# Will this change to a Trainium2 kernel pass its check?

The kernel runs 3 model parts in a row (sana, mpt1b, qwenmoe) on the 8 cores of one Trainium2 chip. It is written with Tile and Bass and kept as a source tree under src/, which a build step joins into one file. The check builds it, runs it in the instruction-level simulator with the race detector on, and compares the outputs with a reference. The source before the change passes.

## The change

~~~diff
--- a/src/common/stream.py
+++ b/src/common/stream.py
@@ -6,6 +6,8 @@
         self.tc, self.nc, self.turn, self.pool_turn = tc, tc.nc, 0, 0
         self.ring = [tc.alloc_semaphore(f"stream{i}") for i in range(RING)]
         self.pool_ring = [tc.alloc_semaphore(f"pool_stream{i}") for i in range(POOL_RING)]
+    def store(self, dst, src):
+        self.nc.sync.dma_start(out=dst, in_=src, max_dma_last_dim=SHORT)
     def load(self, tile, pairs, pool=(), queue=None, after=None, short=False):
         if short:
             pairs = [(dst[:, s], src[:, s]) for dst, src in pairs for s in range(dst.shape[1])]
--- a/src/mpt1b/order.py
+++ b/src/mpt1b/order.py
@@ -43,7 +43,7 @@
     live |= {"hid_m": {}, "hidT_m": {}, "part_m": {}, "y1_own": {}}
     live["recv_m"] = {i: mem.place("recv_m", [P, 8, cfg.OWN], BF16) for i in range(cfg.TILES)}
     live["y1"] = kit.nc.dram_tensor("y1_all", [cfg.TILES * P, cfg.WIDTH], BF16)
-    weights, rows_in, turn_rows, next_qkv, next_sums, load, next_turn, next_scores, next_values, next_project, next_finish = later
+    weights, rows_in, turn_rows, next_qkv, next_sums, load, next_turn, next_scores, next_values, next_project, next_residual, next_finish = later
     with kit.exchange.block("out", [*(x[:] for x in live["recv_m"].values()), live["y1"][:, :], *shared], 8):
         up.product(kit, 0, 0)
         up.product(kit, 0, 1)
@@ -55,6 +55,7 @@
         up.turn(kit, 1, 0)
         weights(kit, down.finish(kit, 0))
         output.send_tokens(kit)
+        first_output(kit)
         up.turn(kit, 1, 1)
         down.product(kit, 1, range(4))
         rows_in(kit)
@@ -63,7 +64,6 @@
         up.product(kit, 2, 1)
         next_qkv(kit)
         load(kit)
-        first_output(kit)
         up.turn(kit, 2, 0)
         down.finish(kit, 1)
         up.turn(kit, 2, 1)
@@ -75,6 +75,7 @@
         output.send(kit, (0, 1))
         next_values(kit)
         next_project(kit)
+        next_residual(kit)
         down.finish(kit, 2)
         output.send(kit, (2,))
         next_finish(kit)
--- a/src/mpt1b/output.py
+++ b/src/mpt1b/output.py
@@ -7,5 +7,5 @@
     every = kit.live["y1"]
     rows = slice(tiles[0] * P, (tiles[-1] + 1) * P)
     moves = lambda rank: [(every[i * P:(i + 1) * P, rank * cfg.OWN:(rank + 1) * cfg.OWN], kit.live["y1_own"][i][:]) for i in tiles]
-    kit.exchange.to_root(moves, lambda: kit.nc.sync.dma_start(out=kit.outs[1][rows, :], in_=every[rows, :]))
+    kit.exchange.to_root(moves, lambda: kit.stream.store(kit.outs[1][rows, :], every[rows, :]))
 
--- a/src/qwenmoe/project.py
+++ b/src/qwenmoe/project.py
@@ -11,16 +11,18 @@
         matmul.add_up(nc, bank[:b], [(live["mixT_q"][:, h * b:(h + 1) * b], live["wo_q"][:, h, at]) for h in (0, 1)])
         evac.copy(kit, part[:, at], bank[:b], "act" if c % 2 else "dve")
     kit.exchange.to_root(lambda rank: [(live["parts_q"][rank * b:(rank + 1) * b, :], part)])
+def residual(kit):
+    live = kit.live
+    live["sum_q"] = [kit.mem.bank("mm4", [P, 512])[:cfg.SEQS] for _ in range(4)]
+    for c, bank in enumerate(live["sum_q"]):
+        kit.nc.tensor.matmul(bank, lhsT=live["ident"][0:cfg.ROWS, 1:cfg.ROWS:2], rhs=live["x_q"][:, c * 512:(c + 1) * 512], start=True, stop=False)
 def finish(kit):
     kit.live["out_q"] = kit.mem.place("y2_q", [cfg.SEQS, cfg.WIDTH], BF16)
-    kit.live["sum_q"] = [kit.mem.bank("mm4", [P, 512])[:cfg.SEQS] for _ in range(4)]
     kit.exchange.on_root(lambda: add_up(kit), "PE", "Activation", "DVE", "SP")
 def add_up(kit):
     live = kit.live
-    terms = (live["ident"][0:cfg.ROWS, 1:cfg.ROWS:2], live["x_q"]), (live["pick"][:], live["parts_q"])
-    for first, (lhsT, rhs) in enumerate(terms):
-        for c, bank in enumerate(live["sum_q"]):
-            kit.nc.tensor.matmul(bank, lhsT=lhsT, rhs=rhs[:, c * 512:(c + 1) * 512], start=first == 0, stop=first == 1)
+    for c, bank in enumerate(live["sum_q"]):
+        kit.nc.tensor.matmul(bank, lhsT=live["pick"][:], rhs=live["parts_q"][:, c * 512:(c + 1) * 512], start=False, stop=True)
     for c, bank in enumerate(live["sum_q"]):
         at = slice(c * 512, (c + 1) * 512)
         evac.copy(kit, live["out_q"][:, at], bank, "act" if c % 2 else "dve")
--- a/src/sana/order.py
+++ b/src/sana/order.py
@@ -33,6 +33,8 @@
             own_columns = shares.own_columns(kit, ("g_m", "b_m"))
             shares.row_share(kit, "wup", "sana_w_mup", "sana_b_mup")
             next_load(kit)
+            for piece in (0, 1):
+                shares.down_share(kit, piece)
         if i > 0:
             keys.keys_values_out(kit, i - 1)
         keys.keys_values(kit, i)
@@ -59,9 +61,9 @@
             (mix.rows_of, a), (queries.turn, b), (queries.rows, c), (mix.send, a),
             (mix.rows_of, b), (queries.turn, c), (queries.rows, d), (mix.send, b),
             (mix.rows_of, c), (queries.turn, d), (mix.send, c), (mix.rows_of, d), (mix.send, d),
-            (project.residual, columns), (matmul.keep_clock, 8), (project.product, a), (project.product, b), (project.statistics, a), (project.product, c), (load_down, 0), (project.normalize, a), (project.statistics, b),
-            (project.product, d), (project.normalize, b), (matmul.keep_clock, 3), (mlp.up, a), (load_down, 1), (project.statistics, c), (project.normalize, c),
-            (mlp.up, b), (load_down, 2), (project.statistics, d), (project.normalize, d),
+            (project.residual, columns), (matmul.keep_clock, 8), (project.product, a), (project.product, b), (project.statistics, a), (project.product, c), (project.normalize, a), (project.statistics, b),
+            (project.product, d), (project.normalize, b), (matmul.keep_clock, 3), (mlp.up, a), (load_down, 2), (project.statistics, c), (project.normalize, c),
+            (mlp.up, b), (project.statistics, d), (project.normalize, d),
         ):
             stage(kit, i)
 def products(kit, next_shared, next_rows):
--- a/src/sana/output.py
+++ b/src/sana/output.py
@@ -9,5 +9,5 @@
             out.append((every[at, rank * cfg.MAIN:(rank + 1) * cfg.MAIN], mine[:, 0:cfg.MAIN]))
             out.append((every[at, most + rank * tail:most + (rank + 1) * tail], mine[:, cfg.MAIN:]))
         return out
-    kit.exchange.to_root(moves, lambda: kit.nc.sync.dma_start(out=kit.outs[0][:, :], in_=every[:, :]))
+    kit.exchange.to_root(moves, lambda: kit.stream.store(kit.outs[0][:, :], every[:, :]))
 
--- a/src/sana/shares.py
+++ b/src/sana/shares.py
@@ -55,6 +55,6 @@
     kit.stream.load(dst, *parts, after=after)
     kit.live.setdefault(name, {}).update({s: dst[:, s - first, :] for s in steps})
 PIECES = range(0, 6), range(6, 12), range(12, 18)
-def down_share(kit, piece, after):
+def down_share(kit, piece, after=None):
     row_share(kit, "wdn", "sana_w_mdown", "sana_b_mdown", PIECES[piece], after)
 
--- a/src/schedule.py
+++ b/src/schedule.py
@@ -20,7 +20,7 @@
     mpt_loads.mlp_down(kit, kit.live["turned"])
     shared = rows_in.begin(kit)
     kit.live["y0"] = y0 = kit.nc.dram_tensor("y0_all", [sana_config.ROWS, sana_config.WIDTH], BF16)
-    mpt.products(kit, [*shared, y0[:, :]], sana_output.send, (qwen_weights, rows_in.normalize, rows_in.turn, qkv.product, qkv.add_up, qwen_loads.output, qkv.turn, scores.run, values.run, project.run, project.finish))
+    mpt.products(kit, [*shared, y0[:, :]], sana_output.send, (qwen_weights, rows_in.normalize, rows_in.turn, qkv.product, qkv.add_up, qwen_loads.output, qkv.turn, scores.run, values.run, project.run, project.residual, project.finish))
 def qwen_weights(kit, after):
     qwen_loads.projections(kit, after)
     qwen_loads.cached(kit, "v")
~~~

## Review

The change loads wdn pieces 0 and 1 in first_half of src/sana/order.py without after, splits residual out of finish in src/qwenmoe/project.py, moves first_output, and adds stream.store with a DMA option. Which files make up src/?

~~~text
$ wc -l src/*
    1 src/NAME
  206 src/build.py
   61 src/common/arena.py
   17 src/common/consts.py
   19 src/common/evac.py
   40 src/common/exchange.py
   23 src/common/kit.py
   10 src/common/matmul.py
   19 src/common/norm.py
   20 src/common/pipeline.py
   27 src/common/rows.py
   17 src/common/softmax.py
   30 src/common/stream.py
    7 src/common/transpose.py
   30 src/common/vectors.py
   19 src/main.py
   12 src/mpt1b/bias.py
   10 src/mpt1b/config.py
   21 src/mpt1b/down.py
   17 src/mpt1b/ln_in.py
   36 src/mpt1b/loads.py
   80 src/mpt1b/order.py
   10 src/mpt1b/output.py
   10 src/mpt1b/plan.py
   16 src/mpt1b/project.py
   24 src/mpt1b/qkv.py
   12 src/mpt1b/scores.py
   16 src/mpt1b/up.py
   16 src/mpt1b/values.py
   11 src/qwenmoe/cache.py
   11 src/qwenmoe/config.py
   28 src/qwenmoe/loads.py
   10 src/qwenmoe/plan.py
   27 src/qwenmoe/project.py
   39 src/qwenmoe/qkv.py
   14 src/qwenmoe/rotary.py
   26 src/qwenmoe/rows_in.py
   12 src/qwenmoe/scores.py
   22 src/qwenmoe/values.py
    7 src/sana/blocks.py
   11 src/sana/config.py
   24 src/sana/keys.py
   23 src/sana/ln_in.py
   36 src/sana/loads.py
   20 src/sana/mix.py
   30 src/sana/mlp.py
   80 src/sana/order.py
   12 src/sana/output.py
    9 src/sana/plan.py
   23 src/sana/project.py
   17 src/sana/queries.py
   59 src/sana/shares.py
   14 src/sana/states.py
   26 src/schedule.py
 1417 total
~~~

The list shows 1417 lines of source, with src/common/stream.py at 30 lines. What are SHORT, RING and POOL_RING in src/common/stream.py, and how does load order its DMAs and semaphores?

~~~text
$ cat -n src/common/stream.py | sed -n '1,30p'
1	from concourse import mybir
2	RING, POOL_RING = 14, 6
3	SHORT = 1024
4	class Stream:
5	    def __init__(self, tc):
6	        self.tc, self.nc, self.turn, self.pool_turn = tc, tc.nc, 0, 0
7	        self.ring = [tc.alloc_semaphore(f"stream{i}") for i in range(RING)]
8	        self.pool_ring = [tc.alloc_semaphore(f"pool_stream{i}") for i in range(POOL_RING)]
9	    def load(self, tile, pairs, pool=(), queue=None, after=None, short=False):
10	        if short:
11	            pairs = [(dst[:, s], src[:, s]) for dst, src in pairs for s in range(dst.shape[1])]
12	        done = {}
13	        if pairs:
14	            sem = self.ring[self.turn % RING]
15	            self.turn += 1
16	            done[sem, 16 * len(pairs)] = [tile]
17	        if pool:
18	            pool_sem = self.pool_ring[self.pool_turn % POOL_RING]
19	            self.pool_turn += 1
20	            done[pool_sem, 16 * len(pool)] = [tile]
21	        with self.tc.tile_critical(name="load", done=done):
22	            if after is not None:
23	                info = mybir.DependencyInfo(mybir.DependencyClass.Sync, mybir.DependencyReason.DATA)
24	                self.tc.add_manual_dep(self.tc.active_crit_inst, after.ins.name, info, reason="load policy")
25	            for dst, src in pairs:
26	                more = {"max_dma_last_dim": SHORT} if short else {}
27	                (queue or self.nc.sync).dma_start(out=dst, in_=src, **more).then_inc(sem, 16)
28	            for dst, src in pool:
29	                with self.nc.allow_non_contiguous_dma("vectors of a few hundred values"):
30	                    self.nc.gpsimd.dma_start(out=dst, in_=src).then_inc(pool_sem, 16)
~~~

SHORT is 1024 at line 3, and load takes ring semaphores in program order of calls (lines 14 and 15), passing done to tile_critical and an optional manual dependency (lines 22 to 24). Which memory names do row_share pieces in src/sana/shares.py place?

~~~text
$ cat -n src/sana/shares.py | sed -n '1,59p'
1	from concourse.bass import ds
2	from src.common.kit import BF16, F32, P
3	from src.sana import config as cfg
4	MOST = 8 * cfg.MAIN
5	def own(ap, core, axis):
6	    main, tail = ds(core * cfg.MAIN, cfg.MAIN), ds(core * cfg.TAIL + MOST, cfg.TAIL)
7	    cut = (lambda at: ap[at]) if axis == 0 else (lambda at: ap[:, at])
8	    return [(slice(0, cfg.MAIN), cut(main)), (slice(cfg.MAIN, cfg.OWN), cut(tail))]
9	def both(kit, ap, axis):
10	    return own(ap, kit.sp_id, axis)[0], own(ap, kit.pool_id, axis)[1]
11	def own_columns(kit, names):
12	    raw, cols = kit.mem.place("own_raw", [P, len(names), 3], BF16), kit.mem.place("own_cols", [P, len(names), 3], F32)
13	    kit.nc.gpsimd.memset(raw[:], 0.0)
14	    pairs = []
15	    for k, name in enumerate(names):
16	        (_, main), (_, tail) = own(kit.ins[f"sana_{name}"], kit.pool_id, 0)
17	        pairs += [(raw[:, k, 0:2], main.rearrange("(j p) -> p j", j=2)), (raw[0:cfg.TAIL, k, 2:3], tail[:, None])]
18	        kit.live[name] = cols[:, k, :]
19	    kit.stream.load(raw, [], pairs)
20	    return lambda: kit.nc.vector.tensor_copy(out=cols[:], in_=raw[:])
21	def residuals(kit):
22	    live, mem, ins = kit.live, kit.mem, kit.ins
23	    live["xres"] = xres = mem.place("xres_s", [P, cfg.TILES, cfg.OWN], BF16)
24	    live["bo"] = bo = mem.place("bo_s", [P, cfg.OWN], BF16)
25	    sp, pool = ([(xres[:, :, at], x.rearrange("(t p) c -> p t c", p=P))] for at, x in both(kit, ins["sana_x"], 1))
26	    kit.stream.load(xres, sp, pool)
27	    sp, pool = ([(bo[:, at], x[None, :].to_broadcast([P, x.shape[0]]))] for at, x in both(kit, ins["sana_b_o"], 0))
28	    kit.stream.load(bo, sp, pool)
29	def mix_share(kit):
30	    kit.live["wo"] = wo = kit.mem.place("wo_s", [P, cfg.STEPS, cfg.OWN], BF16)
31	    parts = []
32	    for at, cols in both(kit, kit.ins["sana_w_o"], 1):
33	        rows = cols[0:7 * cfg.WIN, :].rearrange("(c q) n -> q c n", c=7)
34	        pairs = [(wo[:, j:14:2, at], rows[j * P:(j + 1) * P]) for j in (0, 1)]
35	        pairs.append((wo[64:P, 14, at], cols[cfg.LAST + 64:cfg.LAST + P, :]))
36	        pairs.append((wo[:, 15, at], cols[cfg.LAST + P:cfg.LAST + 2 * P, :]))
37	        parts.append(pairs)
38	    for pairs, (at, cols) in zip(parts, both(kit, kit.ins["sana_w_o"], 1)):
39	        for c in range(8):
40	            first = min(cfg.WIN * c, cfg.LAST) + 2 * P
41	            pairs.append((wo[16 * c:16 * c + 16, 16:18, at], cols[first:first + 32, :].rearrange("(p h) n -> p h n", h=2)))
42	    kit.stream.load(wo, *parts)
43	def row_share(kit, name, weight, bias, steps=range(cfg.STEPS), after=None):
44	    first, main = steps[0], range(steps[0], min(steps[-1] + 1, 16))
45	    dst = kit.mem.place(f"{name}_s", [P, len(steps), cfg.OWN], BF16)
46	    parts = []
47	    for at, cols in own(kit.ins[weight], kit.sp_id, 1) if after else both(kit, kit.ins[weight], 1):
48	        parts.append([(dst[:, 0:len(main), at], cols[main[0] * P:(main[-1] + 1) * P, :].rearrange("(s p) n -> p s n", p=P))])
49	        if steps[-1] == 17:
50	            parts[-1].append((dst[0:96, 16 - first:18 - first, at], cols[MOST:, :].rearrange("(q h) n -> q h n", h=2)))
51	    if steps[-1] == 17:
52	        parts[1] += [(dst[96:97, 16 - first, at], x[None, :]) for at, x in own(kit.ins[bias], kit.sp_id if after else kit.pool_id, 0)]
53	    if after:
54	        parts = [parts[0] + parts[1]]
55	    kit.stream.load(dst, *parts, after=after)
56	    kit.live.setdefault(name, {}).update({s: dst[:, s - first, :] for s in steps})
57	PIECES = range(0, 6), range(6, 12), range(12, 18)
58	def down_share(kit, piece, after):
59	    row_share(kit, "wdn", "sana_w_mdown", "sana_b_mdown", PIECES[piece], after)
~~~

What does src/common/arena.py do with a name handed to place or bank?

~~~text
$ cat -n src/common/arena.py | sed -n '1,61p'
1	from concourse import mybir
2	BYTES = {mybir.dt.float32: 4, mybir.dt.bfloat16: 2, mybir.dt.int32: 4}
3	TOTAL = 212858
4	SIZES = (
5	    ("const", 2048),
6	    ("small", 2048),
7	    ("outer", 30336),
8	    ("proj", 32896),
9	    ("up", 32768),
10	    ("early", 32768),
11	    ("acts", 58368),
12	    ("rows", 8128),
13	    ("turn", 12736),
14	)
15	COMMON = {
16	    "ident": ("const", 0, 256, 1), "mask": ("const", 256, 256, 1), "ones": ("const", 512, 256, 1), "rows": ("const", 768, 256, 1),
17	    "block_cols": ("const", 1024, 160, 1), "cols": ("const", 1184, 160, 1), "cols_raw": ("small", 1600, 96, 1), "spare": ("const", 1408, 4, 1), "power": ("const", 1376, 4, 1),
18	    "stats": ("small", 1696, 128, 2), "mv": ("small", 256, 32, 4), "rstd": ("small", 384, 32, 4), "spread": ("small", 512, 32, 4),
19	    "stat_own": ("small", 640, 32, 4), "stat_all": ("rows", 6784, 192, 7),
20	    "soft_top": ("small", 1344, 32, 2), "soft_sum": ("small", 1408, 32, 2), "soft_inv": ("small", 1472, 32, 2), "soft_kept": ("small", 1536, 32, 2),
21	    "x1": ("rows", 0, 1120, 4), "y0": ("rows", 4480, 576, 4),
22	    "calm": ("turn", 6144, 1024, 1), "turned": ("turn", 0, 768, 3), "normal": ("turn", 2304, 576, 3),
23	}
24	BANK = 2048
25	BANKS = {
26	    "k": (0, 2), "v": (2, 2), "q": (0, 2), "nd": (2, 2),
27	    "mm": (0, 3), "calm": (3, 1), "tr": (4, 4),
28	    "ab": (0, 2), "c": (2, 1), "pv": (3, 1), "s": (4, 2), "tr2": (6, 2),
29	    "mm4": (0, 4), "one": (4, 2), "keys": (6, 2),
30	}
31	class Arena:
32	    def __init__(self, ctx, tc, *plans):
33	        first, at = {}, 0
34	        for name, size in SIZES:
35	            first[name], at = at, at + size
36	        assert at <= TOTAL, at
37	        limit = dict(SIZES)
38	        self.spans = {}
39	        for plan in (COMMON, *plans):
40	            for name, (region, offset, size, slots) in plan.items():
41	                assert name not in self.spans and offset + (-(-size // 32) * 32) * slots <= limit[region], name
42	                self.spans[name] = (first[region] + offset, size, slots)
43	        self.pool = ctx.enter_context(tc.sbuf_pool(name="arena", bufs=1))
44	        self.psum = ctx.enter_context(tc.psum_pool(name="banks", bufs=1))
45	    def place(self, name, shape, dtype):
46	        at, size, slots = self.spans[name]
47	        need = BYTES[dtype]
48	        for n in shape[1:]:
49	            need *= n
50	        assert need <= size, (name, need, size)
51	        return self.pool.tile(list(shape), dtype, name=name, tag=name, offset=at, bufs=slots)
52	    def bank(self, kind, shape, dtype=mybir.dt.float32):
53	        first, slots = BANKS[kind]
54	        whole = self.psum.tile([128, BANK // BYTES[dtype]], dtype, name=kind, tag=kind, offset=first * BANK, bufs=slots)
55	        return shaped(whole, shape)
56	def shaped(whole, shape):
57	    n = 1
58	    for x in shape[1:]:
59	        n *= x
60	    part = whole[:shape[0], 0:n]
61	    return part if len(shape) == 2 else part.rearrange("p (a b) -> p a b", b=shape[2])
~~~

Which entries does the sana plan hold, with names, offsets and sizes?

~~~text
$ grep -rnE . src/sana/plan.py
1:SPANS = {
2:    "wo_s": ("outer", 0, 10080, 1), "wup_s": ("outer", 10112, 10080, 1), "wdn_s": ("outer", 20224, 3360, 3),
3:    "wkv_s": ("early", 0, 6912, 3), "wq_s": ("early", 20736, 3456, 3), "h2all_s": ("up", 0, 18432, 1),
4:    "x_s": ("acts", 0, 4480, 4), "mixall_s": ("acts", 0, 18432, 1),
5:    "hT_s": ("acts", 18432, 18432, 1), "hidall_s": ("acts", 18432, 18432, 1),
6:    "k_s": ("acts", 36864, 2304, 1), "v_s": ("acts", 39168, 2304, 1), "xres_s": ("acts", 41472, 2240, 1), "bo_s": ("acts", 43712, 576, 1),
7:    "state_s": ("acts", 44288, 832, 1), "q_s": ("acts", 45120, 576, 3), "qT_s": ("acts", 46848, 768, 3), "mixed_s": ("acts", 49152, 576, 3),
8:    "own_raw": ("small", 1952, 32, 1), "own_cols": ("const", 1536, 32, 1), "hid": ("turn", 4032, 576, 3), "den_s": ("turn", 5760, 64, 3), "xb_s": ("turn", 8192, 4480, 1),
9:}
~~~

Which entries does the qwenmoe plan hold, and which of them could meet the wdn pieces?

~~~text
$ grep -rnE . src/qwenmoe/plan.py
1:SPANS = {
2:    "wqkv_q": ("outer", 0, 24576, 1), "diag_q": ("outer", 24576, 2048, 1), "brow_q": ("outer", 26624, 1536, 1), "turn_q": ("outer", 28160, 256, 1),
3:    "v_q": ("proj", 0, 8192, 2), "kT_q": ("acts", 36864, 16448, 1), "k_q": ("early", 0, 8192, 2), "wo_q": ("up", 0, 8192, 1),
4:    "parts_q": ("proj", 28672, 4096, 1), "x_q": ("acts", 8192, 4096, 1),
5:    "pick": ("const", 1504, 32, 1), "mixT_q": ("const", 1600, 64, 1), "vT_q": ("const", 1664, 128, 1), "new_q": ("const", 1792, 128, 1), "gather": ("const", 1920, 64, 1),
6:    "h_q": ("turn", 0, 4096, 1), "qkv_part": ("turn", 0, 1536, 1), "part_q": ("turn", 0, 4096, 1),
7:    "y2_q": ("turn", 4096, 4096, 1), "turn_b": ("turn", 4096, 1024, 1), "hT_q": ("turn", 8192, 1024, 1),
8:    "qe_q": ("turn", 8192, 514, 1), "qp_q": ("turn", 8768, 514, 1), "vrow_q": ("turn", 9312, 512, 1), "turned_q": ("turn", 9824, 1024, 1),
9:    "turn_a": ("turn", 10848, 1024, 1), "own_q": ("turn", 11872, 256, 1), "pT_q": ("turn", 12128, 512, 1),
10:}
~~~

Which entries does the mpt1b plan hold, and which could meet the wdn pieces?

~~~text
$ grep -rnE . src/mpt1b/plan.py
1:SPANS = {
2:    "wqkv_m": ("proj", 0, 24576, 1), "wo_m": ("proj", 24576, 8192, 1), "wdn_m": ("early", 0, 8192, 4), "wup_m": ("up", 0, 8192, 4),
3:    "slope": ("const", 1440, 8, 1), "slope_raw": ("const", 1472, 4, 1),
4:    "kT_m": ("outer", 10112, 1536, 1), "v_m": ("outer", 11648, 1536, 1), "qk_m": ("outer", 13184, 1024, 2),
5:    "qT_m": ("outer", 15232, 512, 2), "mixed_m": ("outer", 16256, 512, 2),
6:    "s_m": ("outer", 20224, 1536, 2), "soft_e": ("outer", 23296, 768, 2), "soft_p": ("outer", 24832, 768, 2), "pT_m": ("outer", 26368, 768, 2),
7:    "gap": ("outer", 27904, 1536, 1), "y1": ("outer", 28416, 512, 3),
8:    "hT_m": ("early", 18432, 12288, 1), "mixall_m": ("acts", 0, 12288, 1), "h2all_m": ("acts", 12288, 4096, 3), "alibi": ("acts", 55296, 3072, 1),
9:    "hid_m": ("acts", 24576, 1024, 4), "hidT_m": ("acts", 28672, 1024, 6), "part_m": ("acts", 0, 4096, 2), "recv_m": ("proj", 16384, 4096, 3),
10:}
~~~

The plans put wdn_s at outer 20224 with 3 slots of 3360 bytes, beside wqkv_q, diag_q, brow_q, turn_q and s_m, soft_e, soft_p, pT_m, gap and y1 in outer. Hazards: outer bytes shared by wdn_s; two added pool_ring loads wrapping 6 semaphores; PSUM banks mm4 held from residual to finish. In src/mpt1b/order.py, where does first_output come?

~~~text
$ cat -n src/mpt1b/order.py | sed -n '1,80p'
1	from src.common import evac
2	from src.common.kit import ACT, BF16, F32, P
3	from src.mpt1b import bias, config as cfg, down, output, project, qkv, scores, up, values
4	HALF = range(0, 8), range(8, 16)
5	def attention(kit, fill):
6	    live, mem = kit.live, kit.mem
7	    live["mix_m"] = mix = mem.place("mixall_m", [P, cfg.TILES, cfg.STEPS, P], BF16)
8	    live["h2_m"] = h2 = [mem.place("h2all_m", [P, cfg.STEPS, P], BF16) for _ in range(cfg.TILES)]
9	    live["stat_m"] = {i: mem.place("stat_all", [P, 8, 6], F32) for i in range(cfg.TILES)}
10	    live |= {"x1_m": {}, "ln2_m": {}}
11	    with kit.exchange.block("mpt", [mix[:], *(x[:] for x in h2), *(x[:] for x in live["stat_m"].values())], 9):
12	        evac.load_table(kit, ACT.Exp)
13	        bias.build(kit)
14	        qkv.product(kit, 0)
15	        qkv.turn(kit, 0)
16	        qkv.product(kit, 1, HALF[0])
17	        scores.rows(kit, 0)
18	        qkv.product(kit, 1, HALF[1])
19	        qkv.turn(kit, 1)
20	        values.mix(kit, 0)
21	        qkv.product(kit, 2, HALF[0])
22	        scores.rows(kit, 1)
23	        qkv.product(kit, 2, HALF[1])
24	        qkv.turn(kit, 2)
25	        values.mix(kit, 1)
26	        scores.rows(kit, 2)
27	        project.product(kit, 0)
28	        values.mix(kit, 2)
29	        project.product(kit, 1)
30	        evac.load_table(kit, ACT.Gelu_apprx_tanh)
31	        project.statistics(kit, 0)
32	        project.product(kit, 2)
33	        project.normalize(kit, 0)
34	        fill(kit, range(0, 3))
35	        project.statistics(kit, 1)
36	        project.normalize(kit, 1)
37	        fill(kit, range(3, 6))
38	        project.statistics(kit, 2)
39	        project.normalize(kit, 2)
40	        fill(kit, range(6, 8))
41	def products(kit, shared, first_output, later):
42	    live, mem = kit.live, kit.mem
43	    live |= {"hid_m": {}, "hidT_m": {}, "part_m": {}, "y1_own": {}}
44	    live["recv_m"] = {i: mem.place("recv_m", [P, 8, cfg.OWN], BF16) for i in range(cfg.TILES)}
45	    live["y1"] = kit.nc.dram_tensor("y1_all", [cfg.TILES * P, cfg.WIDTH], BF16)
46	    weights, rows_in, turn_rows, next_qkv, next_sums, load, next_turn, next_scores, next_values, next_project, next_finish = later
47	    with kit.exchange.block("out", [*(x[:] for x in live["recv_m"].values()), live["y1"][:, :], *shared], 8):
48	        up.product(kit, 0, 0)
49	        up.product(kit, 0, 1)
50	        up.turn(kit, 0, 0)
51	        up.product(kit, 1, 0)
52	        up.turn(kit, 0, 1)
53	        down.product(kit, 0, range(4))
54	        up.product(kit, 1, 1)
55	        up.turn(kit, 1, 0)
56	        weights(kit, down.finish(kit, 0))
57	        output.send_tokens(kit)
58	        up.turn(kit, 1, 1)
59	        down.product(kit, 1, range(4))
60	        rows_in(kit)
61	        up.product(kit, 2, 0)
62	        turn_rows(kit)
63	        up.product(kit, 2, 1)
64	        next_qkv(kit)
65	        load(kit)
66	        first_output(kit)
67	        up.turn(kit, 2, 0)
68	        down.finish(kit, 1)
69	        up.turn(kit, 2, 1)
70	        next_sums(kit)
71	        down.product(kit, 2, range(0, 2))
72	        next_turn(kit)
73	        next_scores(kit)
74	        down.product(kit, 2, range(2, 4))
75	        output.send(kit, (0, 1))
76	        next_values(kit)
77	        next_project(kit)
78	        down.finish(kit, 2)
79	        output.send(kit, (2,))
80	        next_finish(kit)
~~~

Which docs lines speak of done and tile_critical?

~~~text
$ grep -rnE 'done=|tile_critical|max_dma_last_dim|start=False|accumulation group' docs
(library or docs, not printed)
~~~

In src/mpt1b/down.py, do product and finish take PSUM banks that meet mm4 (banks 0 to 3)?

~~~text
$ cat -n src/mpt1b/down.py | sed -n '1,21p'
1	from src.common import evac, matmul
2	from src.common.kit import ALU, BF16, P
3	from src.mpt1b import config as cfg
4	def product(kit, i, chunks):
5	    live, mem = kit.live, kit.mem
6	    if chunks[0] == 0:
7	        live["part_m"][i] = mem.place("part_m", [P, cfg.WIDTH], BF16)
8	    part, turned, weights = live["part_m"][i], [live["hidT_m"][i, half] for half in (0, 1)], live["wdn_m"]
9	    def group(c):
10	        at, engine = slice(c * 512, (c + 1) * 512), "act" if c % 2 else "dve"
11	        steps = [(turned[s // 4][:, s % 4, :], weights[s][:, at]) for s in range(8)]
12	        return mem.bank("mm4", [P, 512]), steps, engine, lambda bank: evac.copy(kit, part[:, at], bank, engine)
13	    kit.pipeline.run([group(c) for c in chunks], [*turned, *live["wdn_tiles"]], [part])
14	    if chunks[-1] == 3:
15	        kit.exchange.send((live["recv_m"][i][:], part[:], "R p (S f) -> S p R f", None), form="rearrange")
16	def finish(kit, i):
17	    live, mem = kit.live, kit.mem
18	    bank = mem.bank("one", [P, cfg.OWN])
19	    matmul.add_up(kit.nc, bank[:], [(live["ident"][:], live["recv_m"][i][:, c, :]) for c in range(8)])
20	    live["y1_own"][i] = mine = mem.place("y1", [P, cfg.OWN], BF16)
21	    return kit.nc.vector.tensor_tensor(mine[:], bank[:], live["x1_m"][i][:], op=ALU.add)
~~~

down.finish takes bank kind one (banks 4 and 5 by arena line 29), apart from mm4. The docs grep pointed to programming-models/02-tile.md lines 135 to 160 on done. What do these lines say of sections that share a semaphore?

~~~text
$ cat -n docs/trainium-docs/programming-models/02-tile.md | sed -n '116,166p'
(library or docs, not printed)
~~~

The 02-tile.md lines showed that, for a semaphore listed in done=, Tile holds back an increment until the section before it has reached its full count there, which bears on both rings. Which config lines set WIDTH, ROWS, OWN, TILES and the order in sana?

~~~text
$ grep -rnE = src/sana/config.py
1:ROWS, WIDTH, HEAD = 512, 2240, 32
2:TILES = 4
3:ORDER = (1, 2, 3, 0)
4:WIN, LAST = 288, 1952
5:MAIN, TAIL = 256, 24
6:OWN = MAIN + TAIL
7:STEPS = 18
8:REST = 32
9:EPS = 1e-5
10:DIV_EPS = 1e-6
11:STAT_CHUNKS = 5
~~~

Of the hazards, the outer bytes, ring order and mm4 banks are taken as closed; the split of the sana store remains open. Does the check pass with this?

## Verdict

1. The change loads wdn pieces 0 and 1 in first_half without after, moves first_output behind send_tokens, still in block out, opens the qwen sums in residual, and stores with a 1024 limit.
2. Outer bytes: wdn_s starts at 20224 with 3 slots of 3360. In the three plans the other early outer entries are wo_s and wup_s, below 20224; the later mpt1b and qwenmoe entries are separate tiles whose overlap Tile orders. Closed.
3. Without after, row_share splits the load over SP and Pool, and done lists both semaphores (stream.py 16 to 20). The six-entry pool ring now wraps earlier, but 02-tile.md says that, for a semaphore listed in done=, an increment is held back until the section before it has reached its count. Closed.
4. mm4: between residual and finish, order.py calls down.finish, which takes kind one, banks 4 and 5, and output.send, which takes none. The group on other cores stays open, but add_up, the reader, runs on the root only. Closed.
5. Weighing most: the split of the 512 by 2240 store. Flattened, 512 * 2240 is 1120 * 1024 elements, so it likely divides. The splitting rule was not read, so this stays open, weighed as likely harmless.

Forecast: passes.

## The check

~~~text
tile_stack_sana_mpt1b_qwenmoe.py: 52 modules, 1271 lines
Relative error of output 0 in the simulator: 2.831e-03
Relative error of output 1 in the simulator: 4.243e-03
Relative error of output 2 in the simulator: 5.263e-03
1 passed
~~~

## What the pass rests on

The run passed with errors of 2.831e-03, 4.243e-03 and 5.263e-03, so the store split is accepted, though the rule stays unread. The order of residual after project.run, which both take mm4 with 4 slots, is a choice the change rests on. Which lines of 02-tile.md tell what happens when a tag's slots are all still held?

~~~text
$ grep -rnE 'slot.{0,80}(releas|deadlock|wait)|releas.{0,80}slot|deadlock' docs/trainium-docs/programming-models/02-tile.md
(library or docs, not printed)
~~~

How does src/qwenmoe/project.py stand in the changed kernel, with residual and finish split?

~~~text
$ cat -n src/qwenmoe/project.py | sed -n '1,29p'
1	from src.common import evac, matmul
2	from src.common.kit import BF16, P
3	from src.qwenmoe import config as cfg
4	def run(kit):
5	    live, mem, nc = kit.live, kit.mem, kit.nc
6	    b = cfg.SEQS
7	    part = mem.place("part_q", [P, cfg.WIDTH], BF16)[:b, :]
8	    for c in range(4):
9	        bank = mem.bank("mm4", [P, 512])
10	        at = slice(c * 512, (c + 1) * 512)
11	        matmul.add_up(nc, bank[:b], [(live["mixT_q"][:, h * b:(h + 1) * b], live["wo_q"][:, h, at]) for h in (0, 1)])
12	        evac.copy(kit, part[:, at], bank[:b], "act" if c % 2 else "dve")
13	    kit.exchange.to_root(lambda rank: [(live["parts_q"][rank * b:(rank + 1) * b, :], part)])
14	def residual(kit):
15	    live = kit.live
16	    live["sum_q"] = [kit.mem.bank("mm4", [P, 512])[:cfg.SEQS] for _ in range(4)]
17	    for c, bank in enumerate(live["sum_q"]):
18	        kit.nc.tensor.matmul(bank, lhsT=live["ident"][0:cfg.ROWS, 1:cfg.ROWS:2], rhs=live["x_q"][:, c * 512:(c + 1) * 512], start=True, stop=False)
19	def finish(kit):
20	    kit.live["out_q"] = kit.mem.place("y2_q", [cfg.SEQS, cfg.WIDTH], BF16)
21	    kit.exchange.on_root(lambda: add_up(kit), "PE", "Activation", "DVE", "SP")
22	def add_up(kit):
23	    live = kit.live
24	    for c, bank in enumerate(live["sum_q"]):
25	        kit.nc.tensor.matmul(bank, lhsT=live["pick"][:], rhs=live["parts_q"][:, c * 512:(c + 1) * 512], start=False, stop=True)
26	    for c, bank in enumerate(live["sum_q"]):
27	        at = slice(c * 512, (c + 1) * 512)
28	        evac.copy(kit, live["out_q"][:, at], bank, "act" if c % 2 else "dve")
29	    kit.nc.sync.dma_start(out=kit.outs[2][:, :], in_=live["out_q"][:])
~~~

02-tile.md line 48 says that the first write to a tile placed with offset= is held until the final use of every tile written before it on the same bytes, while project.py lines 9 and 16 both take mm4, which has 4 slots by arena.py line 29. What happens when residual comes ahead of project.run?

The order of next_project before next_residual in src/mpt1b/order.py guards the 4 mm4 slots. Residual holds all 4 until add_up has copied them, and add_up needs parts_q, which run sends with to_root after taking mm4 itself. With residual first, run's first bank waits for a sum_q tile whose last use stands later in the trace, in finish, and that use waits for run's sends. Tile's scheduler should find no slot and refuse the build as a deadlock.

~~~diff
--- a/src/mpt1b/order.py
+++ b/src/mpt1b/order.py
@@ -74,8 +74,8 @@
         down.product(kit, 2, range(2, 4))
         output.send(kit, (0, 1))
         next_values(kit)
+        next_residual(kit)
         next_project(kit)
-        next_residual(kit)
         down.finish(kit, 2)
         output.send(kit, (2,))
         next_finish(kit)
~~~

The build should stop with a deadlock message from Tile's scheduler, in which an mm4 tile of project.run waits for a slot held by the sum_q tiles; the 8 cores should never run.

~~~text
tile_stack_sana_mpt1b_qwenmoe.py: 52 modules, 1271 lines
E   concourse.bass_interp.DeadlockException: Deadlock detected!
E   Tile mm4_3945 (needed by I-3946, InstMatmult from src/common/matmul.py:5) is waiting for a slot of tag 'mm4' (without tag= or offset=, a tile's tag is its name) of pool 'banks' (bufs=4); all of that tag's slots are held by mm4_3936, mm4_3937, mm4_3938, mm4_3939.
E   If the tiles on a line above must be live at the same time, raise bufs= for their tag or give some of them another tag.
E   If tiles on the same bytes must be live at the same time, give one of them other bytes, for example with offset= or a larger ring window.
Core 0 deadlocked waiting for tile slot mm4_3945 (space=PSUM, bytes=262144, tag=Some("mm4_banks_98")) in I-3946
(cores stuck: [0]; every core's waits and its program are in check.log)
1 failed
~~~

## Why

In src/mpt1b/order.py, next_residual follows next_project and precedes next_finish. In src/qwenmoe/project.py, run takes mm4 four times and copies each bank into part_q before residual takes four mm4 tiles as sum_q. Those are kept for add_up, called from finish, which on the root copies them into out_q; down.finish, in between, takes kind "one". The changed kernel passed; with only residual moved ahead of run, Tile's scheduler stopped the build with a deadlock: mm4_3945 waited for a slot while mm4_3936 to mm4_3939 held all four. The runs do not isolate the earlier wdn_s loads, the moved first_output or the 1024 limit in stream.store.

In these runs, the build held where sum_q took its four mm4 slots after project.run had taken its own, and failed where sum_q took them first and kept them for the later add_up.

Read before the verdict: src/common/stream.py:1-30, src/sana/shares.py:1-59, src/common/arena.py:1-61, src/mpt1b/order.py:1-80, src/mpt1b/down.py:1-21, docs/trainium-docs/programming-models/02-tile.md:116-166.
